# Will this change to a Trainium2 kernel pass its check?

The kernel runs 3 model parts in a row (swinl, vae, smol135) on the 8 cores of one Trainium2 chip. It is written with Tile and Bass and kept as a source tree under src/, which a build step joins into one file. The check builds it, runs it in the instruction-level simulator with the race detector on, and compares the outputs with a reference. The source before the change passes.

## The change

~~~diff
--- a/src/swinl/attn.py
+++ b/src/swinl/attn.py
@@ -41,6 +41,8 @@
     jobs = [(2 * t + j, k, 256 * k + 128 * t) for k in range(3) for t in range(2)]
     jobs += [(4, k, 768 + 128 * (k % 2)) for k in ((0, 1), (2,))[j]]
     for tile, k, col in jobs:
+        if j and p == 5 and col >= 512:
+            ps, col = m.bank[7][:].bitcast(BF16), col - 512
         i = P.transpose(out=ps[:, col : col + 128], in_=s.p[:, UNITS * (p % 3) + tile, 128 * k : 128 * k + 128], identity=m.c.eye)
     i.then_inc(l.pe, 1)
 def evacuate(m, l, p, at, j, dve=False):
@@ -49,19 +51,15 @@
     if p >= 4:
         q.wait_ge(l.pe, at.pe + PE[f"O{(p - 4) // 2}"])
     q.wait_ge(l.pe, at.pe + PE[f"{'TU'[j]}{p}"])
-    cols = slice(0, (1024, 896)[j])
-    if j and p == 5:
-        if not act:
-            q.wait_ge(l.act, at.act + ACT["F5"])
-        cols = slice(0, 448) if act else slice(448, 896)
-    out, ps = s.pt[:, p % 4, j, cols], m.bank[4 + j][:].bitcast(BF16)[:, cols]
+    n, first = ((1024, 896)[j], 0) if j == 0 or p < 5 else ((512, 0) if act else (384, 512))
+    out, ps = s.pt[:, p % 4, j, first : first + n], m.bank[7 if dve else 4 + j][:].bitcast(BF16)[:, 0:n]
     if act:
         q.activation(out=out, in_=ps, func=COPY).then_inc(l.act, 1)
     else:
         q.tensor_copy(out, ps).then_inc(l.dve, 1)
 def mix(m, l, g, at):
     s, P = m.s, m.nc.tensor
-    for name in (f"E{2 * g}", f"E{2 * g + 1}", f"F{2 * g}", f"{'G' if g == 2 else 'F'}{2 * g + 1}", *(("v0", "v1", "v2") if g == 0 else (f"N{g - 1}",))):
+    for name in (f"E{2 * g}", f"E{2 * g + 1}", f"F{2 * g}", f"F{2 * g + 1}", *(("G5",) if g == 2 else ()), *(("v0", "v1", "v2") if g == 0 else (f"N{g - 1}",))):
         P.wait_ge(*((l.act, at.act + ACT[name]) if name in ACT else (l.dve, at.dve + DVE[name])))
     for k in range(3):
         for i in range(4):
~~~

## Review

The diff moves the last 384 columns of transpose group U5 to bank 7 and drops a wait on F5. This read opens src/swinl/attn.py from the top: what do the transpose and evacuate functions wait for, and who else uses bank 7?

~~~text
$ cat -n src/swinl/attn.py | sed -n '1,80p'
1	from src.common.api import ALU, BF16, COPY, EXP, LN, X, ds
2	from src.common.stream import landed
3	from src.swinl import plan
4	from src.swinl.config import ACT, DVE, ON_ACT, PE, UNITS
5	def unit(m, u):
6	    return m.bank[u % 4][:, 0:320]
7	def scores(m, l, u, at):
8	    s, P, p, j = m.s, m.nc.tensor, u // UNITS, u % UNITS
9	    g, t = p // 2, j // 2
10	    if j == 0:
11	        P.wait_ge(l.pool, at.pool + p + 1)
12	        P.wait_ge(l.act, at.act + ACT[f"k{g}"])
13	        if p % 2 == 0:
14	            landed(P, m.rings[0], *plan.BIAS[g])
15	    if u >= 4:
16	        P.wait_ge(l.act, at.act + ACT[f"X{u - 4}"])
17	    ps = unit(m, u)
18	    parts = ((ps, 2 * p + j % 2),) if t < 2 else ((ps[0:64], 2 * p), (ps[64:128], 2 * p + 1))
19	    for out, h in parts:
20	        n = 128 if t < 2 else 64
21	        P.matmul(out, lhsT=m.c.flip[:, 0:n], rhs=s.bias[g][:, h % 4, 256 - 128 * t : 576 - 128 * t], start=True, stop=False)
22	        i = P.matmul(out, lhsT=s.qz[:, g, h % 4, 128 * t : 128 * t + n], rhs=s.kt[:, g, :], start=False, stop=True)
23	    i.then_inc(l.pe, 1)
24	def maximum(m, l, u, at):
25	    s, V = m.s, m.nc.vector
26	    V.wait_ge(l.pe, at.pe + PE[f"S{u}"])
27	    V.tensor_reduce(out=s.mx[:, u : u + 1], in_=unit(m, u), axis=X, op=ALU.max, negate=True).then_inc(l.dve, 1)
28	def exp(m, l, u, at):
29	    s, S, p = m.s, m.nc.scalar, u // UNITS
30	    if p >= 3 and u % UNITS == 0:
31	        S.wait_ge(l.pe, at.pe + max(PE[f"T{p - 3}"], PE[f"U{p - 3}"]))
32	    S.wait_ge(l.dve, at.dve + DVE[f"M{u}"])
33	    S.activation(out=s.p[:, u % 15, 0:320], in_=unit(m, u), func=EXP, bias=s.mx[:, u : u + 1]).then_inc(l.act, 1)
34	def flip(m, l, p, at, j):
35	    s, P = m.s, m.nc.tensor
36	    P.wait_ge(l.act, at.act + ACT[f"X{UNITS * p + 4}"])
37	    before = f"{'EF'[j]}{p - 1}"
38	    if p:
39	        P.wait_ge(*((l.act, at.act + ACT[before]) if before in ACT else (l.dve, at.dve + DVE[before])))
40	    ps = m.bank[4 + j][:].bitcast(BF16)
41	    jobs = [(2 * t + j, k, 256 * k + 128 * t) for k in range(3) for t in range(2)]
42	    jobs += [(4, k, 768 + 128 * (k % 2)) for k in ((0, 1), (2,))[j]]
43	    for tile, k, col in jobs:
44	        i = P.transpose(out=ps[:, col : col + 128], in_=s.p[:, UNITS * (p % 3) + tile, 128 * k : 128 * k + 128], identity=m.c.eye)
45	    i.then_inc(l.pe, 1)
46	def evacuate(m, l, p, at, j, dve=False):
47	    s, act = m.s, j == 1 and p in ON_ACT and not dve
48	    q = m.nc.scalar if act else m.nc.vector
49	    if p >= 4:
50	        q.wait_ge(l.pe, at.pe + PE[f"O{(p - 4) // 2}"])
51	    q.wait_ge(l.pe, at.pe + PE[f"{'TU'[j]}{p}"])
52	    cols = slice(0, (1024, 896)[j])
53	    if j and p == 5:
54	        if not act:
55	            q.wait_ge(l.act, at.act + ACT["F5"])
56	        cols = slice(0, 448) if act else slice(448, 896)
57	    out, ps = s.pt[:, p % 4, j, cols], m.bank[4 + j][:].bitcast(BF16)[:, cols]
58	    if act:
59	        q.activation(out=out, in_=ps, func=COPY).then_inc(l.act, 1)
60	    else:
61	        q.tensor_copy(out, ps).then_inc(l.dve, 1)
62	def mix(m, l, g, at):
63	    s, P = m.s, m.nc.tensor
64	    for name in (f"E{2 * g}", f"E{2 * g + 1}", f"F{2 * g}", f"{'G' if g == 2 else 'F'}{2 * g + 1}", *(("v0", "v1", "v2") if g == 0 else (f"N{g - 1}",))):
65	        P.wait_ge(*((l.act, at.act + ACT[name]) if name in ACT else (l.dve, at.dve + DVE[name])))
66	    for k in range(3):
67	        for i in range(4):
68	            pt, j, h = s.pt[:, (2 * g + i // 2) % 4], i % 2, 4 * g + i
69	            c = 768 + 128 * (k % 2) + 64 * j
70	            for bank, lhs in ((6, s.v[:, k, 32 * h : 32 * h + 32]), (7, m.c.ones[:, 0:32])):
71	                out = m.bank[bank][32 * i : 32 * i + 32, :]
72	                P.matmul(out[:, 0:256], lhsT=lhs, rhs=pt[:, j, 256 * k : 256 * k + 256], start=k == 0, stop=k == 2, skip_group_check=True)
73	                last = P.matmul(out[:, 256:320], lhsT=lhs, rhs=pt[:, k // 2, c : c + 64], start=False, stop=k == 2, skip_group_check=True)
74	    last.then_inc(l.pe, 1)
75	def log(m, l, g, at):
76	    m.nc.scalar.wait_ge(l.pe, at.pe + PE[f"O{g}"])
77	    m.nc.scalar.activation(out=m.s.ln[:], in_=m.bank[7][:, 0:320], func=LN).then_inc(l.act, 1)
78	def reciprocal(m, l, g, at):
79	    s, S = m.s, m.nc.scalar
80	    S.wait_ge(l.act, at.act + ACT[f"L{g}"])
~~~

Bank 7 also holds the sums that mix writes (attn.py line 72) and log reads (line 77), so U5 may overwrite O1 sums, and E5 or mix 2 may race with it. The orders and counts come from the tables ACT, DVE, PE, ON_ACT and UNITS imported at attn.py line 4. This read opens src/swinl/config.py: in what order does each engine run U5, O1, L1, F5 and G5?

~~~text
$ cat -n src/swinl/config.py | sed -n '1,80p'
1	D, WINDOW, OWN, HEADS, HEAD = 768, 320, 160, 12, 32
2	FEATS = 6
3	TILES = ((0, 128), (1, 128), (2, 64))
4	HIDDEN = 24
5	SCALE, EPS = 0.176776695, 1e-5
6	PAIRS, UNITS = 6, 5
7	PE_ORDER = (
8	    "Q0 K0 Q1 K1 S0 S1 S2 S3 S4 S5 S6 S7 T0 U0 S8 S9 Q2 S10 S11 S12 V1 U1 S13 T1 S14 S15 S16 K2 S17 U2 V0 T2 S18 V2 S19 S20 O0 "
9	    "T3 S21 U3 S22 S23 S24 O1 S25 S26 S27 S28 S29 T4 U4 T5 U5 O2"
10	).split()
11	DVE_ORDER = (
12	    "q0 q1 M0 M1 M2 M3 M4 M5 M6 M7 E0 F0 M8 M9 q2 M10 M11 M12 v1 F1 E1 M13 M14 M15 M16 M17 F2 v0 E2 M18 v2 M19 M20 E3 N0 C0 "
13	    "M21 M22 M23 M24 M25 M26 N1 C1 M27 M28 M29 E4 E5 G5 N2 C2"
14	).split()
15	ACT_ORDER = (
16	    "k0 k1 X0 X1 X2 X3 X4 X5 X6 X7 X8 X9 X10 X11 X12 X13 X14 k2 X15 X16 X17 X18 X19 X20 L0 R0 F3 X21 X22 X23 L1 R1 X24 X25 X26 "
17	    "X27 X28 X29 F4 F5 L2 R2"
18	).split()
19	PE, DVE, ACT = ({name: n + 1 for n, name in enumerate(order)} for order in (PE_ORDER, DVE_ORDER, ACT_ORDER))
20	ON_ACT = (3, 4, 5)
21	PROJECT_BANK = {"Q0": 7, "K0": 6, "Q1": 7, "K1": 6, "Q2": 7, "V1": 6, "K2": 7, "V0": 6, "V2": 7}
22	BANK_BEFORE = {"Q1": "q0", "K1": "k0", "Q2": "q1", "V1": "k1", "K2": "q2", "V0": "v1", "V2": "k2"}
~~~

The callers decide which evacuations pass dve=True, and other users of the banks decide sharing. This grep asks: where in src/ do bank, evacuate and flip stand?

~~~text
$ grep -rnE 'bank|evacuate|flip\(|attn\.|ON_ACT' src
src/swinl/config.py:20:ON_ACT = (3, 4, 5)
src/swinl/ln2.py:6:    ps = lambda k, c: m.bank[2 * k + c][:80, 0:384]
src/swinl/ln2.py:22:    spot = lambda f: m.bank[4 + f // 3][:].bitcast(BF16)[:, 160 * (f % 3) : 160 * (f % 3) + 160]
src/swinl/mlp.py:11:        ps, cols = m.bank[2 * k + c][:80, 0:384], slice(384 * c, 384 * c + 384)
src/swinl/mlp.py:22:        out = m.bank[6 + f // 3][:, 160 * (f % 3) : 160 * (f % 3) + 160]
src/swinl/mlp.py:30:            out = m.bank[6 + f // 3][:, 160 * (f % 3) + 80 * k : 160 * (f % 3) + 80 * k + 80]
src/swinl/mlp.py:45:        ps = m.bank[UP[u % 4]][:, 0:160]
src/swinl/front.py:6:    one = {"S": attn.scores, "M": attn.maximum, "X": attn.exp, "O": attn.mix, "L": attn.log, "R": attn.reciprocal, "N": attn.divide, "C": attn.own_half}
src/swinl/front.py:7:    two = {"T": (attn.flip, 0), "U": (attn.flip, 1), "E": (attn.evacuate, 0), "F": (attn.evacuate, 1), "G": (attn.evacuate, 1, True)}
src/swinl/front.py:17:            (qkv.project if kind in "KQV" else qkv.evacuate)(m, l, name, at)
src/swinl/front.py:49:        done[l.act, act] = whole([c.vec[0], c.eps, s.mv, s.rs, s.ht, s.kt, s.p, s.mx, s.pt, s.ln, s.rec, *m.bank])
src/swinl/front.py:50:        done[l.pe, pe] = whole([c.tab16, c.ones, s.h, s.ht, s.wq, s.wk, s.wv, *s.bias, s.qz, s.kt, s.v, s.p, s.pt, s.xo, s.bo, c.rows[0], *m.bank])
src/swinl/front.py:51:        done[l.dve, dve] = done.get((l.dve, dve), []) + whole([c.tab16, c.tab32, c.ones, c.ones32, c.eps, c.vec[0], s.bo, c.rows1, s.x, s.h, s.st, s.mv, s.rs, s.ht, s.qt, s.v, s.bv, s.mx, s.pt, s.rec, s.mixo, *m.bank])
src/swinl/attn.py:4:from src.swinl.config import ACT, DVE, ON_ACT, PE, UNITS
src/swinl/attn.py:6:    return m.bank[u % 4][:, 0:320]
src/swinl/attn.py:34:def flip(m, l, p, at, j):
src/swinl/attn.py:40:    ps = m.bank[4 + j][:].bitcast(BF16)
src/swinl/attn.py:46:def evacuate(m, l, p, at, j, dve=False):
src/swinl/attn.py:47:    s, act = m.s, j == 1 and p in ON_ACT and not dve
src/swinl/attn.py:57:    out, ps = s.pt[:, p % 4, j, cols], m.bank[4 + j][:].bitcast(BF16)[:, cols]
src/swinl/attn.py:70:            for bank, lhs in ((6, s.v[:, k, 32 * h : 32 * h + 32]), (7, m.c.ones[:, 0:32])):
src/swinl/attn.py:71:                out = m.bank[bank][32 * i : 32 * i + 32, :]
src/swinl/attn.py:77:    m.nc.scalar.activation(out=m.s.ln[:], in_=m.bank[7][:, 0:320], func=LN).then_inc(l.act, 1)
src/swinl/attn.py:88:    V.tensor_tensor(out=s.mix[g][:], in0=v(m.bank[6][:, 0:320]), in1=v(s.rec[:, g % 2, :]), op=ALU.mult).then_inc(l.dve, 1)
src/swinl/back.py:11:        consts.evacuate(m, l, 1, 7)
src/swinl/back.py:23:        done[l.act, 34] = whole([m.c.vec[1], m.c.eps, s.mv2, s.h2, s.rs2, s.nb2, s.h2t, s.hid, s.xr, *m.bank])
src/swinl/back.py:24:        done[l.dve, 26] = whole([m.c.vec[1], s.st2, s.mv2, s.rs2, s.nb2, s.h2, s.h2t, s.x1, s.xl, s.st1, *m.bank])
src/swinl/back.py:25:        done[l.pe, 33] = whole([m.c.rows[1], m.c.tab16, s.mixo, *s.mixr, s.wo, s.h2, s.h2t, *s.wup, *s.wdn, s.hid, s.x1, *m.bank])
src/swinl/back.py:28:    with m.tc.tile_critical(name="swinl_rows", done={(l.pe, 2): whole([s.xl, s.xr, m.c.tab16, *m.bank[:2]]), (l.dve, 1): whole([s.yo, m.bank[0]]), (l.act, 1): whole([s.yo, m.bank[1]])}):
src/swinl/qkv.py:14:    bank = m.bank[PROJECT_BANK[name]]
src/swinl/qkv.py:20:            i = P.matmul(bank[:p, 0:384], lhsT=s.ht[:, f, 128 * t : 128 * t + p], rhs=s.wv[:, f, :], start=f == 0, stop=f == FEATS - 1)
src/swinl/qkv.py:23:            i = P.matmul(bank[:, 0:320], lhsT=w[:, f, 128 * n : 128 * n + 128], rhs=s.ht[:, f, :], start=f == 0, stop=f == FEATS - 1)
src/swinl/qkv.py:25:def evacuate(m, l, name, at):
src/swinl/qkv.py:27:    bank = m.bank[PROJECT_BANK[name.upper()]]
src/swinl/qkv.py:33:        q.activation(out=s.kt[:, n, :], in_=bank[:, 0:320], func=IDENT, bias=column(m, "swinl_b_k", n)).then_inc(l.act, 1)
src/swinl/qkv.py:35:        q.tensor_scalar(out=s.qt[:, n, :], in0=bank[:, 0:320], scalar1=column(m, "swinl_b_q", n), scalar2=SCALE, op0=ALU.add, op1=ALU.mult).then_inc(l.dve, 1)
src/swinl/qkv.py:38:        q.tensor_tensor(out=s.v[:p, n, :], in0=bank[:p, 0:384], in1=s.bv[:p, :], op=ALU.add).then_inc(l.dve, 1)
src/swinl/out.py:6:        ps, out = m.bank[6 + f // 3][:, 160 * (f % 3) : 160 * (f % 3) + 160], s.xl[:, :, f] if f < 4 else s.xr[:, :, f - 4]
src/swinl/out.py:25:        ps = m.bank[k][:, 0:384].bitcast(BF16)
src/swinl/out.py:31:    V.tensor_copy(s.yo[:80, 0, :], m.bank[0][:80, 0:384].bitcast(BF16)).then_inc(l.dve, 1)
(150 lines in all)
~~~

The grep showed G as the one entry of front.py line 7 with dve true; its list was cut at 40 lines of 150. Hazards: O1 sums in bank 7 overwritten before L1, O2 overwriting G5's source, lost F5 wait, partial-bank accumulation in mix, waits in a cycle. How does src/swinl/front.py issue these, and with which done lists?

~~~text
$ cat -n src/swinl/front.py | sed -n '1,60p'
1	from src.common import consts, stream
2	from src.common.order import Lanes, whole
3	from src.swinl import attn, ln1, oproj, plan, qkv
4	from src.swinl.config import ACT, ACT_ORDER, DVE, DVE_ORDER, PAIRS, PE, PE_ORDER
5	def steps(m, l, at, second):
6	    one = {"S": attn.scores, "M": attn.maximum, "X": attn.exp, "O": attn.mix, "L": attn.log, "R": attn.reciprocal, "N": attn.divide, "C": attn.own_half}
7	    two = {"T": (attn.flip, 0), "U": (attn.flip, 1), "E": (attn.evacuate, 0), "F": (attn.evacuate, 1), "G": (attn.evacuate, 1, True)}
8	    for name in (*PE_ORDER, *DVE_ORDER, *ACT_ORDER):
9	        kind, n = name[0], int(name[1:])
10	        if name == "O2":
11	            oproj.start(m, l, at.act + ACT["X29"], second)
12	        if kind in one:
13	            one[kind](m, l, n, at)
14	        elif kind in two:
15	            two[kind][0](m, l, n, at, *two[kind][1:])
16	        else:
17	            (qkv.project if kind in "KQV" else qkv.evacuate)(m, l, name, at)
18	    for p in range(PAIRS):
19	        qkv.spread(m, l, p, at)
20	def run(m):
21	    nc, c, s, l = m.nc, m.c, m.s, m.lanes[0]
22	    done = {}
23	    with m.tc.tile_critical(name="swinl_front", done=done):
24	        first = plan.front(m)
25	        stream.send(m, m.rings[0], first)
26	        m.pid_dve = nc.vector.snap(nc.vector.partition_id())
27	        m.half_dve = nc.vector.snap(m.pid_dve % 2)
28	        pid = nc.sync.snap(nc.sync.partition_id())
29	        second = plan.back(m, pid)
30	        late = consts.late(m)
31	        nc.sync.wait_ge(l.dve, 3)
32	        stream.send(m, m.rings[0], second, len(first), late, m.latesem)
33	        consts.load(m, l)
34	        ln1.run(m, l, pe=0, act=0, dve=3)
35	        nc.scalar.preload_act_table_set("natural_log_exp_and_others")
36	        at = Lanes(pe=7, act=6, dve=20, pool=2)
37	        stream.landed(nc.vector, m.rings[0], plan.TABLES)
38	        nc.vector.tensor_copy(c.tab16[:, 128:256], c.tab32[:, 128:256]).then_inc(l.dve, 1)
39	        at = at._replace(dve=at.dve + 1)
40	        steps(m, l, at, len(first))
41	        nc.scalar.preload_act_table_set("sqrt_and_others")
42	        pe, act, dve, pool = at.pe + len(PE), at.act + len(ACT), at.dve + len(DVE), at.pool + PAIRS
43	        done |= stream.finished(m.rings[0], first + second)
44	        for g in range(3):
45	            done[l.dve, at.dve + DVE[f"N{g}"]] = [s.mix[g][:]]
46	        done[m.vecsem, 16 * len(consts.EARLY)] = [c.rows[0][:]]
47	        done[m.latesem, 16 * len(late)] = [c.rows[1][:]]
48	        done[l.pool, pool] = whole([s.qz, s.qt, s.p])
49	        done[l.act, act] = whole([c.vec[0], c.eps, s.mv, s.rs, s.ht, s.kt, s.p, s.mx, s.pt, s.ln, s.rec, *m.bank])
50	        done[l.pe, pe] = whole([c.tab16, c.ones, s.h, s.ht, s.wq, s.wk, s.wv, *s.bias, s.qz, s.kt, s.v, s.p, s.pt, s.xo, s.bo, c.rows[0], *m.bank])
51	        done[l.dve, dve] = done.get((l.dve, dve), []) + whole([c.tab16, c.tab32, c.ones, c.ones32, c.eps, c.vec[0], s.bo, c.rows1, s.x, s.h, s.st, s.mv, s.rs, s.ht, s.qt, s.v, s.bv, s.mx, s.pt, s.rec, s.mixo, *m.bank])
~~~

The earlier list was cut. Bank 7 could be shared with a user outside src/swinl or with a late part of the front phase. Where does src/ create the bank tiles, and which bank index 7 users stand in the remaining files?

~~~text
$ grep -rnE 'bank *=|bank\[7|bank\[6|, 7\)|\.bank\b.*(psum|PSUM)|space=.*PSUM|consts\.evacuate|def evacuate' src
src/swinl/mlp.py:22:        out = m.bank[6 + f // 3][:, 160 * (f % 3) : 160 * (f % 3) + 160]
src/swinl/mlp.py:30:            out = m.bank[6 + f // 3][:, 160 * (f % 3) + 80 * k : 160 * (f % 3) + 80 * k + 80]
src/swinl/attn.py:46:def evacuate(m, l, p, at, j, dve=False):
src/swinl/attn.py:77:    m.nc.scalar.activation(out=m.s.ln[:], in_=m.bank[7][:, 0:320], func=LN).then_inc(l.act, 1)
src/swinl/attn.py:88:    V.tensor_tensor(out=s.mix[g][:], in0=v(m.bank[6][:, 0:320]), in1=v(s.rec[:, g % 2, :]), op=ALU.mult).then_inc(l.dve, 1)
src/swinl/plan.py:4:X, EYE, WQ, WK, TABLES, BIAS, WV, BV = (0, 1, 2), 3, (4, 5), (6, 7), 8, ((9, 10), (14, 15), (16, 17)), (11, 12), 13
src/swinl/back.py:9:        consts.columns(m, l, 1, 7)
src/swinl/back.py:11:        consts.evacuate(m, l, 1, 7)
src/swinl/qkv.py:14:    bank = m.bank[PROJECT_BANK[name]]
src/swinl/qkv.py:25:def evacuate(m, l, name, at):
src/swinl/qkv.py:27:    bank = m.bank[PROJECT_BANK[name.upper()]]
src/swinl/out.py:6:        ps, out = m.bank[6 + f // 3][:, 160 * (f % 3) : 160 * (f % 3) + 160], s.xl[:, :, f] if f < 4 else s.xr[:, :, f - 4]
src/swinl/ln1.py:27:    consts.columns(m, l, 0, 7)
src/swinl/ln1.py:41:    consts.evacuate(m, l, 0, 7)
src/vae/attn.py:108:        P.wait_ge(l.dve, 7)
src/vae/attn.py:109:        ps = m.bank[7][:N, 0:384].bitcast(BF16)
src/vae/attn.py:113:        V.wait_ge(l.pe, 7)
src/vae/attn.py:127:        pipes.dense(m, l, (4, 5, 6, 7), v.wv, v.ph, N)
src/vae/blocks.py:106:                P.wait_ge(l.act, 7)
src/common/arena.py:65:    m.bank = [nc.alloc_psum_tensor(f"bank{b}", [128, 512], F32) for b in range(8)]
src/common/consts.py:68:def evacuate(m, l, k, bank):
src/smol135/attn.py:39:        if bank == 4:
src/smol135/attn.py:57:        i = P.matmul(m.bank[7][0:2, COLS * j : COLS * j + COLS], lhsT=d.kr[:, j % 3, :], rhs=q(j), start=True, stop=True)
src/smol135/attn.py:62:            i = P.matmul(m.bank[6][:, at : at + COLS], lhsT=d.kt[:, j, t, :], rhs=q(j), start=True, stop=True)
src/smol135/attn.py:65:    V.tensor_tensor(out=d.sc[0:2, BLOCKS, :], in0=m.bank[7][0:2, 0:36], in1=m.c.newmask[0:2, :], op=ALU.add).then_inc(l.dve, 1)
src/smol135/attn.py:71:    V.tensor_reduce(out=d.mx[:], in_=m.bank[6][:, 0:396].rearrange("p (t j c) -> p j t c", t=BLOCKS, c=2), axis=XY, op=ALU.max).then_inc(l.dve, 1)
src/smol135/attn.py:89:    ps = m.bank[6][:, 0:396]
~~~

Mix accumulates into columns 256 to 320 with start false (attn.py line 73) after transposes have now written the bank. Which lines of docs/ state what a start flag does to the remaining bytes of a PSUM bank, and what transposes write there?

~~~text
$ grep -rnE 'skip_group_check|pending|start=True|start flag|zero region' docs
(library or docs, not printed)
~~~

The lists showed banks as 8 separate allocations (arena.py line 65), no other swinl front user of bank 7 but ln1.py and qkv.py, and the psum page 02-psum.md lines 105 to 169 on the written bits. Does its text leave a group of O1 open when the transposes arrive?

~~~text
$ cat -n docs/trainium-docs/memories/02-psum.md | sed -n '120,175p'
(library or docs, not printed)
~~~

front.py line 11 puts oproj.start ahead of O2, so that file could touch a bank or semaphore between U5 and O2. What does src/swinl/oproj.py contain in full?

~~~text
$ grep -rnE . src/swinl/oproj.py
1:from src.common.stream import landed
2:from src.swinl import plan
3:def spots(m):
4:    return [(k, c, m.bank[2 * k + c][:80, 0:384], slice(384 * c, 384 * c + 384)) for k in range(2) for c in range(2)]
5:def start(m, l, act, second):
6:    s, P = m.s, m.nc.tensor
7:    P.wait_ge(l.act, act)
8:    landed(P, m.rings[0], *(second + k for k in plan.RESIDUAL))
9:    for k, c, ps, cols in spots(m):
10:        P.matmul(ps, lhsT=m.c.eye[:80, :80], rhs=s.xo[:80, k, cols], start=True, stop=False)
11:        P.matmul(ps, lhsT=m.c.ones[:, 0:80], rhs=s.bo[:, cols], start=False, stop=False)
12:def run(m, l, pe):
13:    s, P = m.s, m.nc.tensor
14:    for g in range(3):
15:        for k, c, ps, cols in spots(m):
16:            P.matmul(ps, lhsT=s.mixo[:, g, 80 * k : 80 * k + 80], rhs=s.wo[:, g, cols], start=False, stop=False)
17:    for k, c, ps, cols in spots(m):
18:        for g in range(3):
19:            i = P.matmul(ps, lhsT=s.mixr[g][:, 80 * k : 80 * k + 80], rhs=s.wo[:, 3 + g, cols], start=False, stop=g == 2)
20:        i.then_inc(l.pe, 1)
~~~

Projections use bank 7 early in the PE order (config.py line 21), and s.kt, s.v and l.act are touched there too. What does src/swinl/qkv.py wait for and increment?

~~~text
$ grep -rnE . src/swinl/qkv.py
1:from src.common.api import ALU, IDENT
2:from src.common.consts import column
3:from src.common.stream import landed
4:from src.swinl import plan
5:from src.swinl.config import ACT, BANK_BEFORE, DVE, FEATS, PE, PROJECT_BANK, SCALE, TILES
6:def project(m, l, name, at):
7:    s, P, n = m.s, m.nc.tensor, int(name[1])
8:    ring = m.rings[0]
9:    if name in BANK_BEFORE:
10:        before = BANK_BEFORE[name]
11:        P.wait_ge(*((l.act, at.act + ACT[before]) if before in ACT else (l.dve, at.dve + DVE[before])))
12:    if name in ("Q0", "K0", "V1"):
13:        landed(P, ring, *{"Q": plan.WQ, "K": plan.WK, "V": plan.WV}[name[0]])
14:    bank = m.bank[PROJECT_BANK[name]]
15:    for f in range(FEATS):
16:        if name == "Q0":
17:            P.wait_ge(l.act if f % 2 else l.dve, (at.act if f % 2 else at.dve) - 2 + f // 2)
18:        if name[0] == "V":
19:            t, p = TILES[n]
20:            i = P.matmul(bank[:p, 0:384], lhsT=s.ht[:, f, 128 * t : 128 * t + p], rhs=s.wv[:, f, :], start=f == 0, stop=f == FEATS - 1)
21:        else:
22:            w = s.wq if name[0] == "Q" else s.wk
23:            i = P.matmul(bank[:, 0:320], lhsT=w[:, f, 128 * n : 128 * n + 128], rhs=s.ht[:, f, :], start=f == 0, stop=f == FEATS - 1)
24:    i.then_inc(l.pe, 1)
25:def evacuate(m, l, name, at):
26:    s, V, S, n = m.s, m.nc.vector, m.nc.scalar, int(name[1])
27:    bank = m.bank[PROJECT_BANK[name.upper()]]
28:    q = S if name[0] == "k" else V
29:    if name == "v1":
30:        landed(q, m.rings[0], plan.BV)
31:    q.wait_ge(l.pe, at.pe + PE[name.upper()])
32:    if name[0] == "k":
33:        q.activation(out=s.kt[:, n, :], in_=bank[:, 0:320], func=IDENT, bias=column(m, "swinl_b_k", n)).then_inc(l.act, 1)
34:    elif name[0] == "q":
35:        q.tensor_scalar(out=s.qt[:, n, :], in0=bank[:, 0:320], scalar1=column(m, "swinl_b_q", n), scalar2=SCALE, op0=ALU.add, op1=ALU.mult).then_inc(l.dve, 1)
36:    else:
37:        p = TILES[n][1]
38:        q.tensor_tensor(out=s.v[:p, n, :], in0=bank[:p, 0:384], in1=s.bv[:p, :], op=ALU.add).then_inc(l.dve, 1)
39:def spread(m, l, p, at):
40:    s, G, g = m.s, m.nc.gpsimd, p // 2
(47 lines in all)
~~~

02-psum.md lines 139 and 169 answer that a skipped matmul opens no group and a narrow transpose clears bits and overwrites; oproj.start writes banks 0 to 3 alone; qkv.py lines 20 and 23 close the projection groups. This read asks: which operations on bank 7 in src/common/consts.py precede Q0, and do they close their groups?

~~~text
$ cat -n src/common/consts.py | sed -n '50,85p'
50	    for name, n in EARLY:
51	        ((_, out, src),) = row(m, name, n)
52	        nc.scalar.dma_start(out=out, in_=src).then_inc(m.vecsem, 16)
53	    nc.scalar.preload_act_table_set("sqrt_and_others")
54	    nc.gpsimd.memset(m.s.qz[:], 0.0).then_inc(l.pool, 1)
55	    nc.gpsimd.memset(m.s.p[:, :, 320:384], 0.0).then_inc(l.pool, 1)
56	    V.memset(m.c.ones[:], 1.0).then_inc(l.dve, 1)
57	    V.memset(m.c.ones32[:], 1.0).then_inc(l.dve, 1)
58	    V.memset(m.c.eps[:, 0:1], 1e-5)
59	    V.memset(m.c.eps[:, 1:2], 1e-6)
60	    V.memset(m.s.bo[:], 0.0)
61	    V.memset(m.c.rows1[:], 0.0)
62	    V.memset(m.s.v[64:128, 2, :], 0.0).then_inc(l.dve, 1)
63	def late(m):
64	    return [x for name, n in LATE for x in row(m, name, n)]
65	def columns(m, l, k, bank):
66	    n = (N_EARLY, N_LATE)[k]
67	    m.nc.tensor.transpose(out=m.bank[bank][:, 0:64].bitcast(BF16)[:, 0:n], in_=m.c.rows[k][:n, :], identity=m.c.eye[:n, :n]).then_inc(l.pe, 1)
68	def evacuate(m, l, k, bank):
69	    n = (N_EARLY, N_LATE)[k]
70	    m.nc.vector.tensor_copy(m.c.vec[k][:], m.bank[bank][:, 0:64].bitcast(BF16)[:, 0:n]).then_inc(l.dve, 1)
71	def column(m, name, f=0, n=1):
72	    k, at = m.col[name]
73	    return m.c.vec[k][:, at + f : at + f + n]
~~~

consts.py lines 65 to 70, called with bank 7 at ln1.py lines 27 and 41, show bank 7 first used by one transpose and a DVE copy. The hazards on bank 7, pt and the waits come out ordered on the lines read; does the check on the changed kernel agree?

## Verdict

1. The change sends the U5 transposes with col >= 512 (512, 640, 768) to bank 7 at 0, 128, 256. F5 copies columns 0 to 512 from bank 5, G5 copies 384 columns from bank 7 to pt at 512; G5 no longer waits for F5.
2. Weightiest risk: U5 overwrites the O1 sums in bank 7 before L1 reads them. No wait on L1 is written, but flip waits for X29 and F4 (attn.py lines 36 to 39), and both follow L1 in ACT_ORDER (config.py lines 15 to 18). Closed.
3. O2 rewrites bank 7. The new list of mix waits for G5 and for F5, so both sources are read first. O2 follows U5 on PE. Closed.
4. F5 and G5 may overlap in time. They read different banks and write disjoint columns of pt; each waits for O0 and U5, and O2 waits for both. Closed.
5. Accumulation: a bf16 transpose clears bits and overwrites (02-psum.md line 139); the mix matmuls skip the group check and open no group (line 169), the projections close theirs (qkv.py lines 20 and 23). O2's start matmul on each quadrant clears the bank's bits again, so its columns 256 to 320 overwrite at k 0. Closed.
6. Counts: one increment each for U5, F5 and G5 as before, so the tables hold. O2 waits for F5 and G5, these for U5, U5 for F4: no cycle.
7. Source columns 320 to 384 of p are zeroed (consts.py line 55).

Forecast: passes.

## The check

~~~text
tile_stack_swinl_vae_smol135.py: 32 modules, 1459 lines
Relative error of output 0 in the simulator: 3.998e-03
Relative error of output 1 in the simulator: 4.599e-03
Relative error of output 2 in the simulator: 5.428e-03
1 passed
~~~

## What the pass rests on

The check passed with three output errors of at most 5.428e-03, which agrees with the answer. Of the orders listed in the verdict, take the wait of O2 for G5: E5 precedes G5 on DVE and N1 precedes both, so the other DVE names in the list of mix waits do not cover it. What does the check report when only that wait is removed?

The wait of mix for G5 guards two memories. G5 on DVE reads the last three U5 transposes from bank 7, which the ones matmuls of O2 overwrite, and it writes pt columns 512 to 896 of slot 1, which O2 reads. The remaining waits reach E5 on DVE, one position before G5, and F5 on ACT, which follows X29 and through it M29 on DVE, two positions before E5. Without the wait PE and DVE are unordered on both memories, so the race detector should stop the run.

~~~diff
--- a/src/swinl/attn.py
+++ b/src/swinl/attn.py
@@ -59,7 +59,7 @@
         q.tensor_copy(out, ps).then_inc(l.dve, 1)
 def mix(m, l, g, at):
     s, P = m.s, m.nc.tensor
-    for name in (f"E{2 * g}", f"E{2 * g + 1}", f"F{2 * g}", f"F{2 * g + 1}", *(("G5",) if g == 2 else ()), *(("v0", "v1", "v2") if g == 0 else (f"N{g - 1}",))):
+    for name in (f"E{2 * g}", f"E{2 * g + 1}", f"F{2 * g}", f"F{2 * g + 1}", *(("v0", "v1", "v2") if g == 0 else (f"N{g - 1}",))):
         P.wait_ge(*((l.act, at.act + ACT[name]) if name in ACT else (l.dve, at.dve + DVE[name])))
     for k in range(3):
         for i in range(4):
~~~

The check should report a data race: RaceCondition between a PE matmul of O2 (attn.py, mix) and the DVE tensor_copy of G5 (attn.py, evacuate), on bank 7 or on pt, likely on all 8 workers.

~~~text
tile_stack_swinl_vae_smol135.py: 32 modules, 1459 lines
E   concourse.bass_interp.WorkerRaceCondition: Worker process crashed during simulation: 1 (exit code 1), 2 (exit code 1), 3 (exit code 1), 4 (exit code 1), 5 (exit code 1), 6 (exit code 1), 7 (exit code 1), 8 (exit code 1)
E   Worker 1 raised bass_rust.PsumBankConflict: PSUM bank conflict (core 0): PE WRITE(bank7) and the earlier DVE READ(bank7) both use PSUM bank 7, partitions 0-31, and nothing orders them: the earlier instruction is DVE instruction #78 and engine PE is only synchronized with DVE instructions through #77. Two engines may not access one 2048-byte PSUM bank within the same 32-partition quadrant at the same time, reads included and whether or not their bytes overlap (here partitions 0-127 on DVE and 0-31 on PE): the bank is one single-ported RAM per partition and the hardware does not arbitrate. On trn2 the NEFF runs to completion and NRT reports TRAINIUM_NC_ERROR_TYPE_PSUM_COLLISION (NRT_EXEC_COMPLETED_WITH_ERR, code 1004), a colliding read can return corrupted data and a colliding Activation or DVE write is mostly dropped; measured for every pairing of a PE write, an Activation read or write and a DVE read or write in one block, clean across quadrants and across banks. Order the two with a semaphore wait, or put them on different banks. (neuron-cc's scheduler fences such pairs, in a pa
E   Prior Instruction I-1006 : DVE TensorCopy wait:S[a_pe]>=60 out=[dt.bfloat16@timed_kernel/s_pt_124_set+3584:[[8192, 128], [1, 384]]] in=[dt.bfloat16@bank7_set:[[1024, 128], [1, 384]]]  update:S[a_dve]++1 layer=timed_kernel
E   Current Instruction I-857 :  PE Matmult out=[dt.float32@bank7_set:[[512, 32], [1, 256]]] in=[dt.bfloat16@timed_kernel/s_pt_124_set:[[8192, 128], [1, 256]], dt.bfloat16@timed_kernel/c_ones_96_set:[[128, 128], [1, 32]]] start_tensor_calc=True stop_tensor_calc=False tile_size=(128, 32) tile_position=(0, 0)  layer=timed_kernel
E   Prior READ AP: PhysicalAccessPattern(ap=[[1024, 128], [1, 384]], offset=0, dtype=dt.bfloat16, dynamic_ap_info=None, memref='bank7', memsetref='bank7_set', shape_register=None, bass_ap=None)
E   Current WRITE AP: PhysicalAccessPattern(ap=[[512, 32], [1, 256]], offset=0, dtype=dt.float32, dynamic_ap_info=None, memref='bank7', memsetref='bank7_set', shape_register=None, bass_ap=None)
E   Prior Instruction Traceback:
E     File "test_sim_stack_swinl_vae_smol135.py", line 1161, in test_tile_stack_swinl_vae_smol135
E       _rtest()
E     File "test_sim_stack_swinl_vae_smol135.py", line 867, in test_tile_stack_swinl_vae_smol135
E       _ret = tile_stack_swinl_vae_smol135_kernel(tc, ins, outs)
E     File "src/main.py:22, in tile_stack_swinl_vae_smol135_kernel
E       schedule__run(tc, ins, outs)
E     File "src/schedule.py:27, in schedule__run
E       schedule__layers(m)
E     File "src/schedule.py:30, in schedule__layers
E       swinl_front__run(m)
E     File "src/swinl/front.py:40, in swinl_front__run
E       swinl_front__steps(m, l, at, len(first))
E     File "src/swinl/front.py:15, in swinl_front__steps
E       two[kind][0](m, l, n, at, *two[kind][1:])
E     File "src/swinl/attn.py:59, in swinl_attn__evacuate
E       q.tensor_copy(out, ps).then_inc(l.dve, 1)
E   Current Instruction Traceback:
E     File "test_sim_stack_swinl_vae_smol135.py", line 1161, in test_tile_stack_swinl_vae_smol135
E       _rtest()
E     File "test_sim_stack_swinl_vae_smol135.py", line 867, in test_tile_stack_swinl_vae_smol135
E       _ret = tile_stack_swinl_vae_smol135_kernel(tc, ins, outs)
E     File "src/main.py:22, in tile_stack_swinl_vae_smol135_kernel
E       schedule__run(tc, ins, outs)
E     File "src/schedule.py:27, in schedule__run
E       schedule__layers(m)
E     File "src/schedule.py:30, in schedule__layers
E       swinl_front__run(m)
E     File "src/swinl/front.py:40, in swinl_front__run
E       swinl_front__steps(m, l, at, len(first))
E     File "src/swinl/front.py:13, in swinl_front__steps
E       one[kind](m, l, n, at)
E     File "src/swinl/attn.py:70, in swinl_attn__mix
E       P.matmul(out[:, 0:256], lhsT=lhs, rhs=pt[:, j, 256 * k : 256 * k + 256], start=k == 0, stop=k == 2, skip_group_check=True)
E   (The other workers' errors are in this exception's `raised`, and on stderr.)
1 failed
~~~

## Why

In src/swinl/attn.py, U5 now writes its last three transposes to bank 7, and G5 on DVE copies them into pt. Before O2 overwrites bank 7, mix waits on l.dve for G5; it also waits on l.act for F5. With only the G5 wait removed, the check failed: worker 1 raised PsumBankConflict on bank 7, with PE synchronized with DVE through instruction 77 while G5's read was 78. U5's wait for F4 puts it after L1, which reads the O1 sums. The runs isolate neither that order nor the F5 wait, and the printed error does not test pt.

In both versions that passed, mix waited for G5 before O2's matmuls; with its DVE waits reaching only E5, one position earlier, the kernel with only the G5 wait removed failed.

Read before the verdict: src/swinl/attn.py:1-80, src/swinl/config.py:1-80, src/swinl/front.py:1-60, docs/trainium-docs/memories/02-psum.md:120-175, src/common/consts.py:50-85.
